# Will this change to a Trainium2 kernel pass its check?

The kernel runs 3 model parts in a row (persimmon, moonl, qwen317) on the 8 cores of one Trainium2 chip. It is written with Tile and Bass and kept as a source tree under src/, which a build step joins into one file. The check builds it, runs it in the instruction-level simulator with the race detector on, and compares the outputs with a reference. The source before the change passes.

## The change

~~~diff
--- a/src/common/consts.py
+++ b/src/common/consts.py
@@ -24,7 +24,7 @@
         return lambda: ctx.nc.vector.tensor_copy(self.vec[:, first : first + count], self.raw[:, first : first + count])
     def first(self, ctx):
         nc = ctx.nc
-        self.widen_first = self._load(ctx, FIRST, "scalar")
+        self.widen_first = self._load(ctx, FIRST, "gpsimd")
         nc.scalar.preload_act_table_set("natural_log_exp_and_others")
         nc.gpsimd.memset(self.ident[:], 1.0)
         nc.gpsimd.affine_select(self.ident[:], self.ident[:], pattern=[[-1, P]], compare_op=ALU.is_equal,
--- a/src/common/exchange.py
+++ b/src/common/exchange.py
@@ -26,24 +26,27 @@
 def scatter(ctx, stream, out, in_, pattern="R p S f -> S p R f", **sizes):
     with Exchange(ctx, [out], stream) as ex:
         return ex.scatter(out, in_, pattern, **sizes)
-def publish(ctx, n, mine, tiles, behind):
-    tc, nc = ctx.tc, ctx.nc
-    whole = nc.dram_tensor(f"whole_{n}", [tiles, CORES, OWN, mine.shape[-1]], BF)
-    flat = whole[:, :, :, :].rearrange("i r j f -> (i r j) f")
-    with tc.collective(replica_groups=GROUP, shared_outs=[flat], sems=1, stream=f"publish_{n}") as cc:
+def to_rank0(ctx, stream, slot, mine, whole, behind=None, then=lambda: None):
+    tc = ctx.tc
+    with tc.collective(replica_groups=GROUP, shared_outs=[whole], sems=1, stream=stream) as cc:
         (got,) = cc.sems
         for arm in tc.SwitchCoreId([mybir.EngineType.Pool], n=128):
             rank = arm.logical % CORES
-            own = whole[:, rank, :, :].rearrange("i j f -> (i j) f") if tiles == 1 else whole[:, rank, :, :]
             if rank:
                 peer = get_cc_xor_peer_info(arm.logical, rank)
-                send = cc.remote_dma(own, mine, remote_sem=got, pid=peer.peer_pid, routing_id=peer.peer_routing_id,
+                send = cc.remote_dma(slot(rank), mine, remote_sem=got, pid=peer.peer_pid, routing_id=peer.peer_routing_id,
                                      dma_engine_mask=peer.peer_dma_mask)
             else:
                 total = sum(bin(get_cc_xor_peer_info(arm.logical + r, r).peer_dma_mask).count("1") for r in range(1, CORES))
-                cc.wait_entry_barrier(synchronizes=[flat])
-                send = nc.gpsimd.dma_start(out=own, in_=mine)
-                cc.wait_inc(got, total, acquire=[flat])
-                nc.gpsimd.dma_start(out=ctx.outs[n][:, :], in_=flat)
-            order.after(ctx, send, behind, "the weights go first")
+                cc.wait_entry_barrier(synchronizes=[whole])
+                send = ctx.nc.gpsimd.dma_start(out=slot(0), in_=mine)
+                cc.wait_inc(got, total, acquire=[whole])
+                then()
+            if behind is not None:
+                order.after(ctx, send, behind, "others have the DMA engines")
+def publish(ctx, n, mine, tiles, behind):
+    whole = ctx.nc.dram_tensor(f"whole_{n}", [tiles, CORES, OWN, mine.shape[-1]], BF)
+    flat = whole[:, :, :, :].rearrange("i r j f -> (i r j) f")
+    to_rank0(ctx, f"publish_{n}", lambda rank: whole[:, rank, :, :], mine, flat, behind,
+             lambda: ctx.nc.gpsimd.dma_start(out=ctx.outs[n][:, :], in_=flat))
 
--- a/src/common/places.py
+++ b/src/common/places.py
@@ -5,7 +5,7 @@
 CONST = {
     "ident": _const(0, 256), "mask": _const(256, 256), "ones": _const(512, 256), "pick": _const(768, 32),
     "vec": _const(800, 480), "eps": (32 / 1024, 1280 / 1024, 1312 / 1024), "own16": _const(1344, 32), "own": _const(1376, 192),
-    "source": _const(9248, 256), "vec_rows": _const(1632, 256), "vec_raw": _const(1888, 256), "pick_i": _const(2848, 1152),
+    "source": _const(9248, 64), "vec_rows": _const(1632, 256), "vec_raw": _const(1888, 256), "pick_i": _const(2848, 1152),
     "stats": (160 / 1024, *((2144 + 160 * i) / 1024 for i in range(4))),
     "rows": _const(4000, 4096),
     "x_own": _const(8096, 4096),
@@ -38,14 +38,14 @@
     "m_qT": (2, A + 10), "m_rot": (1.5, A + 12), "m_t1": (3, A + 13.5), "m_t2": (3, W + 121.5), "m_rotT": (1, W + 124.5),
     "m_qL": (5.75, A + 32), "m_p": (1.25, A + 56, A + 57.25, A + 58.5), "m_pT": (2, A + 18, A + 20), "m_mixL": (5.75, A + 24),
     "m_mixT": (2, A + 30), "m_one": (1 / 32, *(A + 55 + i / 32 for i in range(16))), "m_sq": (1, A + 38),
-    "m_x3": (6, A + 32), "m_n3": (3, A + 39), "m_h3": (2, A + 42), "m_h3_all": (5, *(W + 88.5 + 5 * k for k in range(3))),
+    "m_x3": (6, A + 32), "m_n3": (3, A + 39), "m_h3": (2, A + 42), "m_h3_all": (15, W + 88.5),
     "m_hid": (5, A + 44), "m_th": (1.25, A + 10, A + 11.25), "m_gate": (1.25, A + 12.5, A + 13.75),
     "m_part": (3, A + 55, A + 58), "m_arrived": (3, A, A + 3, A + 6, A + 16, A + 19), "m_y1": (3, W + 116),
 }
 QWEN = {
     "k_past": (4, W + 106.5, W + 110.5, W + 84, A + 10), "v_past": (16, W),
     "kT": (8, W + 16, A + 24), "q_w_qkv": (16, W + 60), "q_w_o": (8, W + 76),
-    "q_sums": (1 / 32, A + 61), "q_sq": (1, A + 22.5), "q_n": (4, W + 119), "q_n_all": (4, W + 24), "q_x_all": (3, W + 28),
+    "q_sums": (1 / 32, A + 61), "q_sq": (1, A + 22.5), "q_n": (4, W + 119), "q_hT_own": (0.5, W + 123), "q_hT": (4, W + 24),
     "q_h": (4, W + 31), "q_part": (1, W + 35), "q_arrived": (8, W + 36), "q_y2": (1, W + 44), "q_one": (0.125, W + 45),
     "q_qk": (1, W + 45.125), "q_u": (1, W + 46.125), "q_t": (1, W + 47.125), "q_sq2": (1, W + 48.125), "q_qkv": (0.75, W + 49.125),
     "q_qm": (1, W + 50), "q_p": (1, W + 51), "q_pT": (1, W + 52), "q_dot": (0.5, W + 53), "q_fresh": (0.0625, W + 53.5),
--- a/src/moonl/attention.py
+++ b/src/moonl/attention.py
@@ -32,13 +32,14 @@
     plan.mixL = ctx.tile("m_mixL", [P, c.LT, 2, c.PAIRS, c.MY_TOKENS], BF)
     one_bank, two_banks = Banks(ctx, "m_s", [0, 1, 2, 3]), Banks(ctx, "m_s2", [0, 2])
     ps_t, ps_m, waiting, pTs = Banks(ctx, "m_pT", [4, 5]), Banks(ctx, "m_mix", [6, 7]), [], {}
-    def finish():
+    def turn_next():
         i, par, p = waiting.pop(0)
         if i not in pTs:
             pTs[i] = ctx.tile("m_pT", [P, c.TILES, 2, c.ROWS], BF)
         turn_p(ctx, i, par, p, pTs[i], ps_t)
         if par:
-            mix(ctx, plan, i, pTs[i], ps_m)
+            turned.append(i)
+    turned = []
     with ctx.tc.manual_schedule(engines={mybir.EngineType.PE}):
         for i in ORDER:
             n = 128 * (i + 1)
@@ -47,10 +48,18 @@
                 p, one = ctx.tile("m_p", [c.ROWS, c.TOKENS], BF), ctx.tile("m_one", [P, 8], F32)
                 softmax.rows(ctx, p[:, :n], s[:, :n], one[: c.ROWS, :], ctx.nc.vector)
                 waiting.append((i, par, p))
+                if turned:
+                    t = turned.pop(0)
+                    mix(ctx, plan, t, pTs[t], ps_m)
                 if len(waiting) > BEHIND:
-                    finish()
+                    turn_next()
         while waiting:
-            finish()
+            turn_next()
+            if turned and len(waiting) % 2:
+                t = turned.pop(0)
+                mix(ctx, plan, t, pTs[t], ps_m)
+        for t in turned:
+            mix(ctx, plan, t, pTs[t], ps_m)
 def lift(ctx, plan):
     nc, n = ctx.nc, c.MY_TOKENS
     plan.mixT, ring = ctx.tile("m_mixT", [P, c.HEADS, n], BF), Banks(ctx, "m_lift", [0, 2])
--- a/src/moonl/oproj.py
+++ b/src/moonl/oproj.py
@@ -3,7 +3,7 @@
 from src.common.exchange import Exchange
 from src.common.types import ACT, AX, BF, CORES, F32, P
 from src.moonl import config as c
-STEP = 4
+CHUNKS = (2, 4, 6)
 def project(ctx, plan):
     nc, n, one = ctx.nc, c.MY_TOKENS, ctx.tile("m_one", [P, 8], F32)
     ring = Banks(ctx, "m_x3", [4, 5, 6])
@@ -26,10 +26,11 @@
         nc.vector.tensor_scalar_mul(rows[:, 512 * k : 512 * k + 512], y[:], one[:n, 4:5])
     for k, y in enumerate(ys):
         nc.scalar.copy(plan.x3[:, 512 * k : 512 * k + 512], y[:])
-    own = ctx.tile("m_h3", [P, c.KT * n], BF)
-    turn.with_gain(ctx, Banks(ctx, "m_turn3", [0, 1]), rows, lambda k: own[:, k * n : k * n + n], "moonl_g_m", step=STEP)
-    plan.hg = [ctx.tile("m_h3_all", [P, CORES, STEP * n], BF) for _ in range(c.KT // STEP)]
-    with Exchange(ctx, [h[:] for h in plan.hg], "m_norm") as ex:
-        for k, h in enumerate(plan.hg):
-            plan.hg_arrived = ex.gather(h[:], own[:, k * STEP * n : (k + 1) * STEP * n])
+    own, whole = ctx.tile("m_h3", [P, c.KT * n], BF), ctx.tile("m_h3_all", [P, CORES * c.KT * n], BF)
+    turn.with_gain(ctx, Banks(ctx, "m_turn3", [0, 1]), rows, lambda k: own[:, k * n : k * n + n], "moonl_g_m", step=2)
+    cuts = [sum(CHUNKS[:k]) for k in range(len(CHUNKS) + 1)]
+    plan.hg = [(lo, hi, whole[:, CORES * n * lo : CORES * n * hi].rearrange("p (r f) -> p r f", r=CORES)) for lo, hi in zip(cuts, cuts[1:])]
+    with Exchange(ctx, [h for _, _, h in plan.hg], "m_norm") as ex:
+        for lo, hi, h in plan.hg:
+            plan.hg_arrived = ex.gather(h, own[:, lo * n : hi * n])
 
--- a/src/moonl/up.py
+++ b/src/moonl/up.py
@@ -1,7 +1,6 @@
 from src.common.arena import Banks
 from src.common.types import ACT, ALU, BF, CORES, F32, OWN, P
 from src.moonl import config as c
-from src.moonl.oproj import STEP
 def finish(ctx, plan, m, half, gate, up):
     nc, n = ctx.nc, c.MY_TOKENS
     th, g = ctx.tile("m_th", [P, 4, n], F32), ctx.tile("m_gate", [P, 4, n], F32)
@@ -19,12 +18,11 @@
         step = 1 if m == 0 else len(plan.hg)
         for first in range(0, len(plan.hg), step):
             for (half, part), y in ys.items():
-                for chunk in range(first, first + step):
-                    h4 = plan.hg[chunk][:].rearrange("p r (k t) -> p r k t", t=n)
-                    for k in range(STEP):
-                        kt = STEP * chunk + k
-                        nc.tensor.matmul(y[:], plan.w_gu[:, part, kt, 128 * m : 128 * m + 128], h4[:, 4 * half : 4 * half + 4, k, :],
-                                         start=kt == 0, stop=kt == c.KT - 1)
+                for lo, hi, h in plan.hg[first : first + step]:
+                    h4 = h.rearrange("p r (k t) -> p r k t", t=n)
+                    for k in range(lo, hi):
+                        nc.tensor.matmul(y[:], plan.w_gu[:, part, k, 128 * m : 128 * m + 128], h4[:, 4 * half : 4 * half + 4, k - lo, :],
+                                         start=k == 0, stop=k == c.KT - 1)
         for half in range(2):
             finish(ctx, plan, m, half, ys[half, 0], ys[half, 1])
 
--- a/src/persimmon/attention.py
+++ b/src/persimmon/attention.py
@@ -52,8 +52,8 @@
         normed[0] = ln1.rows(ctx, plan, 0)
         for half, on in enumerate(("act", "dve")):
             ln1.transpose(ctx, plan, 0, normed[0], half, early, on)
-        order.behind(ctx, ctx.const.widen_first(), plan.last_norm, "DVE takes the first tile ahead of the vectors")
         ln1.share_moments(ctx, plan)
+        order.behind(ctx, ctx.const.widen_first(), plan.own_moments, "DVE takes the moments ahead of the vectors")
         qkv.bias_rows(ctx, plan, Banks(ctx, "bias", [6, 7]))
         qkv.scale_weights(ctx, plan)
         for i in range(AHEAD):
@@ -90,9 +90,12 @@
                     normed[ahead + 1] = ln1.rows(ctx, plan, ahead + 1)
                 if len(turned_p) > (0 if project else 1):
                     mix_next()
+                if i >= c.TILES - 2 and h % 2:
+                    begin_next.pop(0)()
         while waiting or turned_p:
             if waiting:
                 turn_next()
             mix_next()
-        begin_next()
+        for begin in begin_next:
+            begin()
 
--- a/src/persimmon/heads.py
+++ b/src/persimmon/heads.py
@@ -5,25 +5,26 @@
 def load_tables(ctx, plan):
     plan.cs, plan.gains = ctx.tile("cs", [P, c.TILES, 2, c.ROT], BF), ctx.tile("gains", [P, 2, c.HEAD], BF)
     for n, name in enumerate(("cos", "sin")):
-        small(ctx, plan.cs[:, :, n, :], ctx.ins[f"persimmon_{name}"].rearrange("(i p) d -> p i d", p=P))
+        small(ctx, plan.cs[:, :, n, :], ctx.ins[f"persimmon_{name}"].rearrange("(i p) d -> p i d", p=P), "gpsimd")
     for n, name in enumerate(("g_qn", "g_kn")):
-        small(ctx, plan.gains[:, n, :], ctx.ins[f"persimmon_{name}"].unsqueeze(0).broadcast_to([P, c.HEAD]))
+        small(ctx, plan.gains[:, n, :], ctx.ins[f"persimmon_{name}"].unsqueeze(0).broadcast_to([P, c.HEAD]), "gpsimd")
 def tables(ctx, plan):
     nc, cs, gains = ctx.nc, plan.cs, plan.gains
     plan.table = ctx.tile("table", [P, c.TILES, 2, c.HEAD], F32)
     plan.swing = ctx.tile("swing", [P, c.TILES, 2, 2 * c.ROT], F32)
-    first = []
+    all_ops = []
     for n, factor in enumerate((c.SCALE, 1.0)):
         g = lambda a, b: gains[:, n, a:b].unsqueeze(1).broadcast_to([P, c.TILES, b - a])
         full, swing = plan.table[:, :, n, :], plan.swing[:, :, n, :]
         for half in range(2):
             lo, hi = 16 * half, 16 * half + 16
-            first.append(nc.vector.scalar_tensor_tensor(full[:, :, lo:hi], cs[:, :, 0, :], factor, g(lo, hi), ALU.mult, ALU.mult))
+            all_ops.append(nc.vector.scalar_tensor_tensor(full[:, :, lo:hi], cs[:, :, 0, :], factor, g(lo, hi), ALU.mult, ALU.mult))
             other = 16 - lo
-            nc.vector.scalar_tensor_tensor(swing[:, :, lo:hi], cs[:, :, 1, :], factor * (2 * half - 1), g(other, other + 16),
-                                           ALU.mult, ALU.mult)
-        nc.vector.tensor_scalar_mul(full[:, :, 32:], g(32, 64), factor)
-    order.behind(ctx, first[0], plan.last_norm, "DVE takes the norm ahead of the tables")
+            all_ops.append(nc.vector.scalar_tensor_tensor(swing[:, :, lo:hi], cs[:, :, 1, :], factor * (2 * half - 1),
+                                                          g(other, other + 16), ALU.mult, ALU.mult))
+        all_ops.append(nc.vector.tensor_scalar_mul(full[:, :, 32:], g(32, 64), factor))
+    for op in all_ops:
+        order.behind(ctx, op, plan.last_norm, "DVE takes the norm ahead of the tables")
 def norm_and_turn(ctx, plan, i, qk):
     nc = ctx.nc
     sq, qn, one = ctx.tile("sq", [P, 512], F32), ctx.tile("qn", [P, 512], F32), ctx.tile("stats", [P, 40], F32)
--- a/src/persimmon/ln1.py
+++ b/src/persimmon/ln1.py
@@ -5,11 +5,12 @@
     n, st = x.shape[0], ctx.tile("stats", [P, 40], F32)
     per, mv = st[:, 0:24].rearrange("p (a b) -> p a b", b=6), st[:n, 24:26]
     norms.moments(ctx, [x[:, 512 * k : 512 * k + 512] for k in range(4)], n, per, mv)
-    ctx.nc.vector.tensor_copy(out[:, 0:1], mv[:, 0:1])
+    last = ctx.nc.vector.tensor_copy(out[:, 0:1], mv[:, 0:1])
     norms.inverse_root(ctx, out[:, 1:2], mv[:, 1:2], c.EPS)
+    return last
 def share_moments(ctx, plan):
     own = ctx.tile("moments", [c.MY_TOKENS, 2], F32)
-    moments(ctx, plan.x, own)
+    plan.own_moments = moments(ctx, plan.x, own)
     plan.moments = ctx.tile("all_moments", [P, c.TILES, 2], F32)
     exchange.gather(ctx, "moments", plan.moments[:], own[:], "R (i j) f -> S (R j) i f", j=OWN)
 def rows(ctx, plan, i):
--- a/src/persimmon/loads.py
+++ b/src/persimmon/loads.py
@@ -7,10 +7,10 @@
         plan.xs[i] = ctx.tile("x", [P, c.WIDTH], BF)
         ctx.stream.load(plan.xs[i][:], ctx.ins["persimmon_x"][128 * i : 128 * i + 128, :])
 def own_rows(ctx, plan):
-    pid = ctx.nc.gpsimd.partition_id()
+    pid = ctx.nc.scalar.partition_id()
     plan.x = ctx.tile("x_own", [c.MY_TOKENS, c.WIDTH], BF)
     for i in range(c.TILES):
-        small(ctx, plan.x[OWN * i : OWN * i + OWN, :], ctx.ins["persimmon_x"][bass.ds(pid * OWN + 128 * i, OWN), :], "gpsimd")
+        small(ctx, plan.x[OWN * i : OWN * i + OWN, :], ctx.ins["persimmon_x"][bass.ds(pid * OWN + 128 * i, OWN), :])
 def qkv(ctx, plan, names):
     if "q" in names:
         plan.w_in = ctx.tile("w_qkv_in", [P, 3, c.KT, c.MY_COLS], BF)
--- a/src/persimmon/oproj.py
+++ b/src/persimmon/oproj.py
@@ -3,13 +3,15 @@
 from src.common.types import BF, CORES, F32, P
 from src.persimmon import config as c
 def begin(ctx, plan):
-    nc, n = ctx.nc, c.MY_TOKENS
-    ring = Banks(ctx, "x1_ps", [0, 1, 2, 3])
-    plan.x1_ps = [ring.next([n, 512], F32) for _ in range(4)]
-    for a, y in enumerate(plan.x1_ps):
-        cols = slice(512 * a, 512 * a + 512)
-        nc.tensor.matmul(y[:], ctx.const.ones[32:33, :n], plan.rows[32:33, cols], start=True, stop=False)
-        nc.tensor.matmul(y[:], ctx.const.ident[:n, :n], plan.x[:, cols], start=False, stop=False)
+    ring, plan.x1_ps = Banks(ctx, "x1_ps", [0, 1, 2, 3]), []
+    return [lambda a=a, step=step: _begin(ctx, plan, ring, a, step) for a in range(4) for step in range(2)]
+def _begin(ctx, plan, ring, a, step):
+    n, cols = c.MY_TOKENS, slice(512 * a, 512 * a + 512)
+    if step == 0:
+        plan.x1_ps.append(ring.next([n, 512], F32))
+        ctx.nc.tensor.matmul(plan.x1_ps[a][:], ctx.const.ones[32:33, :n], plan.rows[32:33, cols], start=True, stop=False)
+    else:
+        ctx.nc.tensor.matmul(plan.x1_ps[a][:], ctx.const.ident[:n, :n], plan.x[:, cols], start=False, stop=False)
 def run(ctx, plan):
     n, got = c.MY_TOKENS, ctx.tile("mix_in", [P, CORES, c.PAIRS * c.MY_TOKENS], BF)
     exchange.scatter(ctx, "mix", got[:], plan.send[:].rearrange("p s a i j -> p s (a i j)"))
--- a/src/persimmon/qkv.py
+++ b/src/persimmon/qkv.py
@@ -1,10 +1,11 @@
-from src.common import evac, turn
+from src.common import evac, order, turn
 from src.common.types import BF, F32, P
 from src.persimmon import config as c
 def scale_weights(ctx, plan):
     plan.w_qkv = ctx.tile("w_qkv", [P, 3, c.KT, c.MY_COLS], BF)
     for k in range(c.KT):
-        ctx.nc.vector.tensor_scalar_mul(plan.w_qkv[:, :, k, :], plan.w_in[:, :, k, :], ctx.const.col("persimmon_g_a", k))
+        mul = ctx.nc.vector.tensor_scalar_mul(plan.w_qkv[:, :, k, :], plan.w_in[:, :, k, :], ctx.const.col("persimmon_g_a", k))
+        order.behind(ctx, mul, plan.own_moments, "DVE takes the own moments first")
 def bias_rows(ctx, plan, ring):
     nc = ctx.nc
     col = ctx.tile("b_col", [P, c.KT, 32], BF)
--- a/src/qwen317/loads.py
+++ b/src/qwen317/loads.py
@@ -1,3 +1,4 @@
+import concourse.bass as bass
 from src.common import evac, order
 from src.common.arena import Banks
 from src.common.stream import small
@@ -31,15 +32,16 @@
         evac.copy(ctx, plan.kT[quarter // 2][:, at : at + 2, :], ps[:])
 def masks(ctx, plan):
     g = ctx.nc.gpsimd
-    plan.of_batch, plan.source = ctx.tile("of_batch", [P, c.BATCH, c.PAIR], BF), ctx.tile("source", [P, c.ROWS], BF)
+    plan.of_batch, plan.source = ctx.tile("of_batch", [P, c.BATCH, c.PAIR], BF), ctx.tile("source", [P, c.PAIR], BF)
     plan.own_row, plan.head = ctx.tile("own_row", [P, c.PAIR], BF), ctx.tile("head", [P, 2], F32)
     def where(tile, pattern, base, row, op=ALU.is_equal, fill=0.0):
         g.affine_select(tile, tile, pattern=pattern, compare_op=op, fill=fill, base=base, channel_multiplier=row)
     g.memset(plan.of_batch[:], 1.0)
     for d in range(c.HEADS_A_KEY):
         where(plan.of_batch[:, :, 16 * d : 16 * d + 16], [[1, 16], [-1, 16]], 0, 0)
-    g.memset(plan.source[:], 1.0)
-    where(plan.source[:], [[0, c.ROWS // 16], [-1, 16]], -OWN * c.SOURCE, 1)
+    g.memset(plan.source[:], 0.0)
+    pid, rows = ctx.nc.sync.partition_id(), slice(OWN * c.SOURCE, OWN * c.SOURCE + OWN)
+    ctx.stream.load(plan.source[64:80, :OWN], ctx.const.ident[rows, bass.ds(pid * OWN, OWN)])
     g.memset(plan.own_row[:], 0.0)
     by_four = plan.own_row[:].rearrange("p (d e f) -> p d e f", d=2, f=4)
     for n in range(c.GROUPS):
--- a/src/qwen317/out.py
+++ b/src/qwen317/out.py
@@ -2,22 +2,25 @@
 from src.common.arena import Banks
 from src.common.types import BF, CORES, F32, P
 from src.qwen317 import config as c
+from src.qwen317.take import OWN
+def begin(ctx, plan, y1):
+    plan.part_ps, plan.parts = Banks(ctx, "q_o", [4]).next([P, 512], F32), ctx.tile("q_arrived", [P, CORES, 512], BF)
+    ctx.nc.gpsimd.memset(plan.parts[:], 0.0)
+    for a in range(4):
+        lo = 512 * a % c.BEFORE
+        ctx.nc.tensor.matmul(plan.part_ps[32 * a : 32 * a + 32, :], plan.source[OWN, :], y1[OWN, lo : lo + 512], start=True, stop=False)
 def run(ctx, plan):
-    nc = ctx.nc
-    ps = Banks(ctx, "q_o", [4]).next([P, 512], F32)
+    nc, ps = ctx.nc, plan.part_ps
     for d in range(2):
         for a in range(4):
             nc.tensor.matmul(ps[32 * a : 32 * a + 32, :], plan.mix[:, 16 * d : 16 * d + 32], plan.w_o[:, d, 512 * a : 512 * a + 512],
-                             start=d == 0, stop=d == 1)
-    part, got = ctx.tile("q_part", [P, 512], BF), ctx.tile("q_arrived", [P, CORES, 512], BF)
+                             start=False, stop=d == 1)
+    part = ctx.tile("q_part", [P, 512], BF)
     nc.scalar.copy(part[:], ps[:])
+    exchange.to_rank0(ctx, "out", lambda r: plan.parts[:, r, :], part[:], plan.parts[:])
     y = Banks(ctx, "q_y2", [0]).next([P, 512], F32)
-    for a in range(4):
-        lo = 512 * a % c.BEFORE
-        nc.tensor.matmul(y[32 * a : 32 * a + 32, :], plan.source[:, :32], plan.x[:, lo : lo + 512], start=True, stop=False)
-    exchange.gather(ctx, "out", got[:], part[:])
     for r in range(CORES):
-        nc.tensor.matmul(y[:], ctx.const.ident[:], got[:, r, :], start=False, stop=r == CORES - 1)
+        nc.tensor.matmul(y[:], ctx.const.ident[:], plan.parts[:, r, :], start=r == 0, stop=r == CORES - 1)
     y2 = ctx.tile("q_y2", [P, 512], BF)
     nc.vector.tensor_copy(y2[:], y[:])
     for a in range(4):
--- a/src/qwen317/take.py
+++ b/src/qwen317/take.py
@@ -1,7 +1,6 @@
-from src.common import norms
+from src.common import exchange, norms
 from src.common.arena import Banks
-from src.common.exchange import Exchange
-from src.common.types import ACT, ALU, BF, F32, P
+from src.common.types import ACT, ALU, BF, CORES, F32, P
 from src.qwen317 import config as c
 OWN = slice(64, 80)
 def squares(ctx, plan, y1, a):
@@ -17,19 +16,16 @@
     n = ctx.tile("q_n", [P, c.WIDTH], BF)
     nc.vector.tensor_scalar_mul(n[OWN, : c.BEFORE], y1[OWN, :], s[OWN, 5:6])
     nc.vector.tensor_copy(n[OWN, c.BEFORE :], n[OWN, : c.WIDTH - c.BEFORE])
-    plan.n, plan.x = ctx.tile("q_n_all", [P, c.WIDTH], BF), ctx.tile("q_x_all", [P, c.BEFORE], BF)
-    with Exchange(ctx, [plan.n[:], plan.x[:]], "take") as ex:
-        ex.gather(plan.n[:], n[OWN, :], "R j f -> S (R j) f")
-        plan.x_arrived = ex.gather(plan.x[:], y1[OWN, :], "R j f -> S (R j) f")
-def turn(ctx, plan):
-    plan.h, ring = ctx.tile("q_h", [P, c.KT, c.ROWS], BF), Banks(ctx, "q_hT", [0, 1, 2, 3])
-    spread = plan.n[:].rearrange("t (p k) -> t k p", k=c.KT)
-    for k in range(0, c.KT, 4):
-        ps = ring.next([P, 4, c.ROWS], F32)
-        for a in range(4):
-            ctx.nc.tensor.matmul(ps[:, a, :], spread[:, k + a, :], plan.source[:], start=True, stop=True)
-        if k % 8:
-            ctx.nc.vector.tensor_copy(plan.h[:, k : k + 4, :], ps[:])
-        else:
-            ctx.nc.scalar.copy(plan.h[:, k : k + 4, :], ps[:])
+    spread, ps = n[OWN, :].rearrange("t (p k) -> t k p", k=c.KT), Banks(ctx, "q_hT", [7]).next([P, c.KT, c.BATCH], BF)
+    for k in range(c.KT):
+        nc.tensor.transpose(ps[:, k, :], spread[:, k, :], ctx.const.ident[OWN, OWN])
+    own, plan.hT = ctx.tile("q_hT_own", [P, c.KT * c.BATCH], BF), ctx.tile("q_hT", [P, CORES, c.KT * c.BATCH], BF)
+    nc.vector.tensor_copy(own[:], ps[:].rearrange("p k b -> p (k b)"))
+    plan.arrived = exchange.gather(ctx, "take", plan.hT[:], own[:])
+def copies(ctx, plan):
+    plan.h = ctx.tile("q_h", [P, c.KT, c.ROWS], BF)
+    got = plan.hT[:, c.SOURCE, :].rearrange("p (k b) -> p k b", b=c.BATCH)
+    for lo, engine in ((0, ctx.nc.vector.tensor_copy), (8, ctx.nc.scalar.copy)):
+        out = plan.h[:, lo : lo + 8, :].rearrange("p k (r b) -> p k r b", b=c.BATCH)
+        engine(out, got[:, lo : lo + 8, :].unsqueeze(2).broadcast_to([P, 8, c.ROWS // c.BATCH, c.BATCH]))
 
--- a/src/schedule.py
+++ b/src/schedule.py
@@ -27,7 +27,7 @@
     loads.biases(ctx, plan)
     ctx.const.rest(ctx)
     loads.o(ctx, plan)
-    attention.run(ctx, plan, lambda: oproj.begin(ctx, plan))
+    attention.run(ctx, plan, oproj.begin(ctx, plan))
     loads.up(ctx, plan)
     loads.down(ctx, plan)
     m_loads.tables(ctx, after)
@@ -76,10 +76,11 @@
     exchange.publish(ctx, 0, plan.y0[:], p.TILES, plan.hg_arrived)
     m_down.run(ctx, plan, lambda a: take.squares(ctx, after, plan.y, a), lambda: take.send(ctx, after, plan.y))
 def qwen(ctx, before, plan):
-    take.turn(ctx, plan)
+    out.begin(ctx, plan, before.y)
+    take.copies(ctx, plan)
     ps = q_heads.project(ctx, plan)
     q_heads.norm_and_turn(ctx, plan, ps)
-    exchange.publish(ctx, 1, before.y[:], m.TILES, plan.x_arrived)
+    exchange.publish(ctx, 1, before.y[:], m.TILES, plan.arrived)
     q_attention.run(ctx, plan)
     out.run(ctx, plan)
 def run(ctx):
~~~

## Review

In src/common/places.py the diff shrinks source, joins the three slots of m_h3_all into one, adds q_hT_own and q_hT, and drops q_n_all and q_x_all. Which byte ranges do these and their neighbours hold in the table before the change?

~~~text
$ cat -n src/common/places.py | sed -n '1,75p'
1	SBUF_KB = 207.5
2	W, A = 16.5, 145.0
3	def _const(byte, size):
4	    return (size / 1024, byte / 1024)
5	CONST = {
6	    "ident": _const(0, 256), "mask": _const(256, 256), "ones": _const(512, 256), "pick": _const(768, 32),
7	    "vec": _const(800, 480), "eps": (32 / 1024, 1280 / 1024, 1312 / 1024), "own16": _const(1344, 32), "own": _const(1376, 192),
8	    "source": _const(9248, 256), "vec_rows": _const(1632, 256), "vec_raw": _const(1888, 256), "pick_i": _const(2848, 1152),
9	    "stats": (160 / 1024, *((2144 + 160 * i) / 1024 for i in range(4))),
10	    "rows": _const(4000, 4096),
11	    "x_own": _const(8096, 4096),
12	    "q_raw": _const(8096, 1024), "own_row": _const(9120, 64), "head": _const(9184, 32), "head_block": _const(9216, 32),
13	    "table": _const(12192, 3072), "swing": _const(15264, 1536),
14	    "m_turn_k": _const(12192, 512), "m_turn_q": _const(12704, 512), "m_cs": _const(13216, 256),
15	    "q_table": _const(13472, 2048), "of_batch": _const(15520, 1024),
16	}
17	PERSIMMON = {
18	    "w_qkv_in": (24, W + 24), "w_qkv": (24, W),
19	    "w_o": (16, *(W + 24 + 16 * a for a in range(4))),
20	    "w_up": (16, *(W + 88.5 + 16 * m for m in range(2))),
21	    "w_down": (8, W, W + 8, W + 16, W + 120.5),
22	    "h": (24, A), "b_qkv": (1.5, A + 59.5), "bias": (1.5, W + 124.5), "moments": (1 / 32, W + 126), "first_moments": (1 / 32, W + 126.125), "all_moments": (1 / 16, W + 126.25), "b_col": (1, W + 126.5),
23	    "x": (4, *(W + 88.5 + 4 * i for i in range(6))), "n1": (4, *(W + 112.5 + 4 * i for i in range(3))),
24	    "qkT": (6, A + 24), "v": (3, A + 30), "sq": (2, A + 33, A + 35), "qn": (2, A + 37, A + 39), "turned": (1, A + 41, A + 42),
25	    "tmp": (2, A + 43, A + 45), "p": (1.5, A + 47, A + 48.5, A + 50), "pT": (1.5, A + 51.5, A + 53, A + 54.5),
26	    "one": (1 / 32, *(A + 56 + i / 32 for i in range(16))), "mix_out": (3, A + 56.5), "mix_in": (3, A + 59.5),
27	    "cs": (0.5, A + 33), "gains": (0.5, A + 35),
28	    "x1": (8, A + 24), "n2": (4, A + 32), "h2": (3, A + 36), "h2_all": (24, A),
29	    "hid": (12, A + 39), "relu": (1.5, A + 51, A + 52.5, A + 54), "y0": (4, A + 51),
30	    "part": (6, A + 56, A + 32), "arrived": (6, *(A + 6 * a for a in range(4))),
31	}
32	MOONL = {
33	    "m_w_q": (54, W + 24), "m_w_kv": (10.5, W + 78),
34	    "m_w_lift": (18, W + 88.5), "m_w_kT": (9, W + 106.5),
35	    "m_w_o": (12, W, W + 12, A + 39),
36	    "m_w_gu": (24, W + 24), "m_w_down": (12, W + 48),
37	    "m_n1": (3, W + 115.5), "m_h": (2, W + 118.5), "m_lat_own": (1, W + 120.5), "m_lat": (5, A), "m_latT": (5, A + 5),
38	    "m_qT": (2, A + 10), "m_rot": (1.5, A + 12), "m_t1": (3, A + 13.5), "m_t2": (3, W + 121.5), "m_rotT": (1, W + 124.5),
39	    "m_qL": (5.75, A + 32), "m_p": (1.25, A + 56, A + 57.25, A + 58.5), "m_pT": (2, A + 18, A + 20), "m_mixL": (5.75, A + 24),
40	    "m_mixT": (2, A + 30), "m_one": (1 / 32, *(A + 55 + i / 32 for i in range(16))), "m_sq": (1, A + 38),
41	    "m_x3": (6, A + 32), "m_n3": (3, A + 39), "m_h3": (2, A + 42), "m_h3_all": (5, *(W + 88.5 + 5 * k for k in range(3))),
42	    "m_hid": (5, A + 44), "m_th": (1.25, A + 10, A + 11.25), "m_gate": (1.25, A + 12.5, A + 13.75),
43	    "m_part": (3, A + 55, A + 58), "m_arrived": (3, A, A + 3, A + 6, A + 16, A + 19), "m_y1": (3, W + 116),
44	}
45	QWEN = {
46	    "k_past": (4, W + 106.5, W + 110.5, W + 84, A + 10), "v_past": (16, W),
47	    "kT": (8, W + 16, A + 24), "q_w_qkv": (16, W + 60), "q_w_o": (8, W + 76),
48	    "q_sums": (1 / 32, A + 61), "q_sq": (1, A + 22.5), "q_n": (4, W + 119), "q_n_all": (4, W + 24), "q_x_all": (3, W + 28),
49	    "q_h": (4, W + 31), "q_part": (1, W + 35), "q_arrived": (8, W + 36), "q_y2": (1, W + 44), "q_one": (0.125, W + 45),
50	    "q_qk": (1, W + 45.125), "q_u": (1, W + 46.125), "q_t": (1, W + 47.125), "q_sq2": (1, W + 48.125), "q_qkv": (0.75, W + 49.125),
51	    "q_qm": (1, W + 50), "q_p": (1, W + 51), "q_pT": (1, W + 52), "q_dot": (0.5, W + 53), "q_fresh": (0.0625, W + 53.5),
52	    "q_mix": (0.125, W + 53.625),
53	}
54	PLACES = CONST | PERSIMMON | MOONL | QWEN
~~~

src/common/places.py line 8 puts source at byte 9248, inside x_own (8096 to 12192) of line 11; q_hT (W+24) and q_arrived (W+36) lie over m_w_gu of line 36, which runs from W+24 to W+48. How does ctx.tile place such overlapping tiles, and what orders a new owner of bytes or of a PSUM bank in src/common/arena.py, imported by the diff?

~~~text
$ cat -n src/common/arena.py | sed -n '1,70p'
1	from contextlib import ExitStack
2	from src.common.places import PLACES, SBUF_KB
3	KB = 1024
4	BANK = 2 * KB
5	SIZE = {"bfloat16": 2, "float32": 4}
6	class Arena:
7	    def __init__(self, tc):
8	        self.stack, self.count, self.turns = ExitStack(), 0, {}
9	        self.sb = self.stack.enter_context(tc.sbuf_pool(name="arena", bufs=1))
10	        self.ps = self.stack.enter_context(tc.psum_pool(name="banks", bufs=1))
11	    def _tag(self, name):
12	        self.count += 1
13	        return f"{name}_{self.count}"
14	    def tile(self, name, shape, dtype):
15	        size, *slots = PLACES[name]
16	        turn = self.turns[name] = self.turns.get(name, -1) + 1
17	        offset, need = int(slots[turn % len(slots)] * KB), SIZE[dtype.name]
18	        for n in shape[1:]:
19	            need *= n
20	        assert need <= size * KB and offset + need <= SBUF_KB * KB and offset % 32 == 0, (name, need, size, offset)
21	        return self.sb.tile(shape, dtype, name=name, tag=self._tag(name), offset=offset)
22	    def bank(self, name, shape, dtype, bank):
23	        return self.ps.tile(shape, dtype, name=name, tag=self._tag(name), offset=bank * BANK)
24	    def close(self):
25	        self.stack.close()
26	class Banks:
27	    def __init__(self, ctx, name, banks):
28	        self.mem, self.name, self.banks, self.turn = ctx.mem, name, list(banks), 0
29	    def next(self, shape, dtype):
30	        bank = self.banks[self.turn % len(self.banks)]
31	        self.turn += 1
32	        return self.mem.bank(self.name, shape, dtype, bank)
~~~

src/common/arena.py lines 20-21 hand each tile a fixed offset after a size check and leave ordering of overlapping tiles to the pool of Tile. In which order does src/schedule.py call masks, take.send, the publishes and the Qwen layer, and how long do the earlier owners live?

~~~text
$ cat -n src/schedule.py | sed -n '1,80p'
1	from src.common import exchange
2	from src.common.arena import Banks
3	from src.moonl import attention as m_attention
4	from src.moonl import config as m
5	from src.moonl import down as m_down
6	from src.moonl import latent
7	from src.moonl import loads as m_loads
8	from src.moonl import oproj as m_oproj
9	from src.moonl import query
10	from src.moonl import up as m_up
11	from src.moonl.plan import Plan as Moonl
12	from src.persimmon import attention, down, heads, ln1, ln2, loads, oproj, up
13	from src.persimmon import config as p
14	from src.persimmon.plan import Plan as Persimmon
15	from src.qwen317 import attention as q_attention
16	from src.qwen317 import heads as q_heads
17	from src.qwen317 import loads as q_loads
18	from src.qwen317 import out, take
19	from src.qwen317.plan import Plan as Qwen
20	def persimmon(ctx, plan, after):
21	    loads.x(ctx, plan, (0,))
22	    loads.qkv(ctx, plan, "qkv")
23	    loads.x(ctx, plan, (1, 2, 3, 4, 5))
24	    ctx.const.first(ctx)
25	    heads.load_tables(ctx, plan)
26	    loads.own_rows(ctx, plan)
27	    loads.biases(ctx, plan)
28	    ctx.const.rest(ctx)
29	    loads.o(ctx, plan)
30	    attention.run(ctx, plan, lambda: oproj.begin(ctx, plan))
31	    loads.up(ctx, plan)
32	    loads.down(ctx, plan)
33	    m_loads.tables(ctx, after)
34	    oproj.run(ctx, plan)
35	    ctx.const.blocks(ctx)
36	    ln2.run(ctx, plan)
37	    ctx.stream.hold(plan.hg_arrived)
38	    m_loads.q(ctx, after)
39	    up.run(ctx, plan)
40	    m_loads.lift(ctx, after)
41	    return down.run(ctx, plan, lambda a: moonl_begins(ctx, plan, after, a), lambda a: load_ahead(ctx, plan, after, a))
42	def load_ahead(ctx, before, plan, a):
43	    if a:
44	        ctx.stream.hold(before.sent[a])
45	        m_loads.o(ctx, plan, a - 1)
46	    if a == 1:
47	        m_loads.turn_lift(ctx, plan)
48	def moonl_begins(ctx, before, plan, a):
49	    plan.y0 = before.y
50	    if a < latent.CHUNKS:
51	        latent.squares(ctx, plan, a)
52	    if a == latent.CHUNKS - 1:
53	        latent.norm(ctx, plan)
54	def moonl(ctx, plan, after, finish_before):
55	    latent.turn_own(ctx, plan)
56	    latent.project(ctx, plan)
57	    query.run(ctx, plan)
58	    finish_before()
59	    ctx.stream.hold(plan.lat_arrived)
60	    keys = [q_loads.keys(ctx, quarter) for quarter in range(4)]
61	    m_loads.mlp(ctx, plan)
62	    q_loads.weights(ctx, after)
63	    latent.turn_all(ctx, plan)
64	    m_attention.run(ctx, plan)
65	    m_attention.lift(ctx, plan)
66	    m_oproj.run(ctx, plan)
67	    ring = Banks(ctx, "kT", [2, 3])
68	    for quarter in range(4):
69	        q_loads.turn_keys(ctx, after, quarter, keys[quarter], ring)
70	    ctx.stream.hold(plan.hg_arrived)
71	    q_loads.values(ctx, after)
72	    q_loads.masks(ctx, after)
73	    q_loads.tables(ctx, after)
74	    m_up.run(ctx, plan)
75	    q_loads.gain(ctx, after, plan.hg_arrived)
76	    exchange.publish(ctx, 0, plan.y0[:], p.TILES, plan.hg_arrived)
77	    m_down.run(ctx, plan, lambda a: take.squares(ctx, after, plan.y, a), lambda: take.send(ctx, after, plan.y))
78	def qwen(ctx, before, plan):
79	    take.turn(ctx, plan)
80	    ps = q_heads.project(ctx, plan)
~~~

The diff lets out.begin use partitions 64 to 80 of source and of y1, and take.copies fill h for heads.project. Which columns of h and which rows does project in src/qwen317/heads.py expect, and which PSUM banks does it take beside bank 4 held by out.begin?

~~~text
$ cat -n src/qwen317/heads.py | sed -n '1,60p'
1	from src.common import norms
2	from src.common.arena import Banks
3	from src.common.types import ACT, ALU, BF, F32
4	from src.qwen317 import config as c
5	def project(ctx, plan):
6	    ps = Banks(ctx, "q_qkv", [4]).next([c.ROWS, 4, c.HEAD], F32)
7	    for k in range(c.KT):
8	        ctx.nc.tensor.matmul(ps[:], plan.h[:, k, :], plan.w_qkv[:, k, :], start=k == 0, stop=k == c.KT - 1)
9	    return ps
10	def norm_and_turn(ctx, plan, ps):
11	    nc = ctx.nc
12	    one = plan.one = ctx.tile("q_one", [c.ROWS, 32], F32)
13	    qk, u, t, sq = (ctx.tile(name, [c.ROWS, 2, c.HEAD], F32) for name in ("q_qk", "q_u", "q_t", "q_sq2"))
14	    plan.qkv = ctx.tile("q_qkv", [c.ROWS, 3, c.HEAD], BF)
15	    nc.vector.tensor_scalar_mul(u[:, 0, :], ps[:, 1, :], plan.head[:, 1:2])
16	    nc.vector.scalar_tensor_tensor(qk[:, 0, :], ps[:, 0, :], plan.head[:, 0:1], u[:, 0, :], ALU.mult, ALU.add)
17	    nc.scalar.copy(qk[:, 1, :], ps[:, 2, :])
18	    for n in range(2):
19	        nc.scalar.activation(sq[:, n, :], qk[:, n, :], ACT.Square, accum_out=one[:, n : n + 1])
20	    norms.inverse_root(ctx, one[:, 2:4], one[:, 0:2], c.EPS, 1.0 / c.HEAD)
21	    nc.scalar.copy(plan.qkv[:, 2, :], ps[:, 3, :])
22	    nc.vector.tensor_tensor(u[:], qk[:], plan.table[:, :, 0, :], ALU.mult)
23	    for lo, other in ((0, 64), (64, 0)):
24	        nc.vector.tensor_tensor(t[:, :, lo : lo + 64], qk[:, :, other : other + 64], plan.table[:, :, 1, lo : lo + 64], ALU.mult)
25	    nc.vector.tensor_tensor(u[:], u[:], t[:], ALU.add)
26	    for n in range(2):
27	        nc.vector.tensor_scalar_mul(plan.qkv[:, n, :], u[:, n, :], one[:, 2 + n : 3 + n])
~~~

src/qwen317/heads.py line 6 takes PSUM bank 4 for q_qkv, and the diff has out.begin take bank 4 for q_o earlier, with out.run accumulating into it later; in the diff of src/schedule.py, project follows out.begin and take.copies. Open hazards: that bank, source inside x_own, q_arrived over m_w_gu, the count in to_rank0. What does lib/concourse do when a tile at an explicit offset overlaps a live one?

~~~text
$ grep -rnE 'offset.*overlap|overlap.*(tile|release|offset)|use.after|released tile|deadlock|Deadlock|already released|stale' lib/concourse
(library or docs, not printed)
~~~

No result of lib/concourse has been weighed yet; this looks at the written rules beside it. Which pages of docs say what a pool of Tile does when a tile with a fixed offset is allocated over one that is still in use?

~~~text
$ grep -rnE 'offset=|overlap|deadlock|released|use after' docs
(library or docs, not printed)
~~~

The docs search pointed to docs/trainium-docs/programming-models/02-tile.md lines 48-65, where overlapping offset tiles are said to get waits at the first write. What happens there to a later access of the earlier tile, which is the case of q_o (out.begin, then out.run) and q_qkv in bank 4?

~~~text
$ cat -n docs/trainium-docs/programming-models/02-tile.md | sed -n '44,70p'
(library or docs, not printed)
~~~

Question carried on: bank 4 of q_o is decided by who is placed in it between out.begin and out.run. Which banks do the rings of the Qwen layer under src/qwen317 take, and is project of heads.py the sole taker of bank 4?

~~~text
$ grep -rnE 'Banks\(' src
src/qwen317/attention.py:7:    ps = Banks(ctx, "q_qT", [5]).next([P, c.ROWS], BF)
src/qwen317/attention.py:11:    s = Banks(ctx, "q_s", [6]).next([c.ROWS, c.PAST], F32)
src/qwen317/attention.py:33:    ps, pT = Banks(ctx, "q_pT", [7]).next([P, c.ST, c.ROWS], BF), ctx.tile("q_pT", [P, c.ST, c.ROWS], BF)
src/qwen317/attention.py:37:    out = Banks(ctx, "q_mix", [5]).next([P, 2, c.BATCH], F32)
src/qwen317/take.py:25:    plan.h, ring = ctx.tile("q_h", [P, c.KT, c.ROWS], BF), Banks(ctx, "q_hT", [0, 1, 2, 3])
src/qwen317/heads.py:6:    ps = Banks(ctx, "q_qkv", [4]).next([c.ROWS, 4, c.HEAD], F32)
src/qwen317/out.py:7:    ps = Banks(ctx, "q_o", [4]).next([P, 512], F32)
src/qwen317/out.py:14:    y = Banks(ctx, "q_y2", [0]).next([P, 512], F32)
src/moonl/latent.py:22:    turn.with_gain(ctx, Banks(ctx, "m_turn", [6, 7]), plan.n1, lambda k: plan.h[:, k, :], "moonl_g_a")
src/moonl/latent.py:25:    ps = Banks(ctx, "m_kv", [0]).next([n, c.LAT + c.ROT], F32)
src/moonl/latent.py:39:    plan.latT, ring = ctx.tile("m_latT", [P, c.LT + 1, c.TOKENS], BF), Banks(ctx, "m_latT", [6, 7])
src/moonl/down.py:30:    ring, sums = Banks(ctx, "m_down", [0, 1, 2, 3]), Banks(ctx, "m_sum", [4, 5, 6])
src/moonl/query.py:7:    plan.qT, ring = ctx.tile("m_qT", [P, c.HEADS, n], BF), Banks(ctx, "m_q", [4, 5])
src/moonl/query.py:16:    rot, ring = ctx.tile("m_rot", [n, c.HEADS, c.ROT], BF), Banks(ctx, "m_rot", [1, 2])
src/moonl/query.py:26:    ps = Banks(ctx, "m_rotT", [3]).next([P, c.PAIRS, n], BF)
src/moonl/query.py:32:    plan.qL, ring = ctx.tile("m_qL", [P, c.LT, c.TILES, 2, c.PAIRS, 16], BF), Banks(ctx, "m_qL", [0, 1, 2, 4, 5])
src/moonl/up.py:16:    plan.hid, ring = ctx.tile("m_hid", [P, c.HT, c.TILES, CORES, OWN], BF), Banks(ctx, "m_gu", [2, 3, 4, 5, 6, 7])
src/moonl/attention.py:33:    one_bank, two_banks = Banks(ctx, "m_s", [0, 1, 2, 3]), Banks(ctx, "m_s2", [0, 2])
src/moonl/attention.py:34:    ps_t, ps_m, waiting, pTs = Banks(ctx, "m_pT", [4, 5]), Banks(ctx, "m_mix", [6, 7]), [], {}
src/moonl/attention.py:56:    plan.mixT, ring = ctx.tile("m_mixT", [P, c.HEADS, n], BF), Banks(ctx, "m_lift", [0, 2])
src/moonl/loads.py:40:    plan.w_kT, ring = ctx.tile("m_w_kT", [P, c.HEADS, c.LAT], BF), Banks(ctx, "m_kT", [6, 7])
src/moonl/oproj.py:9:    ring = Banks(ctx, "m_x3", [4, 5, 6])
src/moonl/oproj.py:30:    turn.with_gain(ctx, Banks(ctx, "m_turn3", [0, 1]), rows, lambda k: own[:, k * n : k * n + n], "moonl_g_m", step=STEP)
src/schedule.py:67:    ring = Banks(ctx, "kT", [2, 3])
src/persimmon/down.py:31:    ring, sums = Banks(ctx, "down", [0, 1, 2, 3]), Banks(ctx, "sum", [4, 5])
src/persimmon/ln2.py:27:    own, ring = ctx.tile("h2", [P, c.KT * n], BF), Banks(ctx, "turn2", [6, 7])
src/persimmon/up.py:16:    ring = Banks(ctx, "up", [0, 1, 2, 3, 4, 5])
src/persimmon/attention.py:33:    ps_qk, ps_v, ps_t, ps_m = (Banks(ctx, name, [bank]) for name, bank in (("qk", 0), ("v", 1), ("turn", 6), ("mix", 7)))
src/persimmon/attention.py:34:    one_bank, two_banks, ps_ln = Banks(ctx, "s", [2, 3, 4]), Banks(ctx, "s2", [2, 4]), Banks(ctx, "ln1", [5])
src/persimmon/attention.py:35:    early, waiting, turned_p, turned, normed = Banks(ctx, "ln1", [2, 3, 4, 5]), [], [], {}, {}
src/persimmon/attention.py:57:        qkv.bias_rows(ctx, plan, Banks(ctx, "bias", [6, 7]))
src/persimmon/oproj.py:7:    ring = Banks(ctx, "x1_ps", [0, 1, 2, 3])
~~~

The docs say the first write of an offset tile waits for the last use of tiles written earlier on its bytes, and the grep shows bank 4 in src/qwen317 taken by heads.py:6 and out.py:7. To make that a cycle, mix must depend on q_qkv: where does src/qwen317/attention.py build plan.mix, and from which reads of plan.qkv?

~~~text
$ cat -n src/qwen317/attention.py | sed -n '1,60p'
1	from src.common import evac
2	from src.common.arena import Banks
3	from src.common.types import ACT, ALU, AX, BF, F32, P
4	from src.qwen317 import config as c
5	def scores(ctx, plan):
6	    nc, one = ctx.nc, plan.one
7	    ps = Banks(ctx, "q_qT", [5]).next([P, c.ROWS], BF)
8	    nc.tensor.transpose(ps[:], plan.qkv[:, 0, :], ctx.const.ident[:])
9	    qm = ctx.tile("q_qm", [P, c.BATCH, c.PAIR], BF)
10	    nc.vector.tensor_tensor(qm[:], ps[:, : c.PAIR].unsqueeze(1).broadcast_to([P, c.BATCH, c.PAIR]), plan.of_batch[:], ALU.mult)
11	    s = Banks(ctx, "q_s", [6]).next([c.ROWS, c.PAST], F32)
12	    for b in range(c.BATCH):
13	        g = b % c.GROUPS
14	        nc.tensor.matmul(s[32 * g : 32 * g + 32, :], qm[:, b, :], plan.kT[b // 8][:, b % 8, :], start=b < c.GROUPS,
15	                         stop=b >= c.BATCH - c.GROUPS)
16	    dot = ctx.tile("q_dot", [c.ROWS, c.HEAD], F32)
17	    nc.vector.tensor_tensor(dot[:], plan.qkv[:, 0, :], plan.qkv[:, 1, :], ALU.mult)
18	    nc.vector.reduce_sum(one[:, 12:13], dot[:], axis=AX.X)
19	    return s
20	def softmax(ctx, plan, s):
21	    nc, one = ctx.nc, plan.one
22	    plan.p, plan.fresh = ctx.tile("q_p", [c.ROWS, c.PAST], BF), ctx.tile("q_fresh", [c.ROWS, c.PAIR], BF)
23	    nc.vector.reduce_max(one[:, 13:14], s[:], axis=AX.X)
24	    nc.vector.tensor_scalar(one[:, 14:15], one[:, 13:14], one[:, 12:13], -1.0, ALU.max, ALU.mult)
25	    nc.scalar.activation(plan.p[:], s[:], ACT.Exp, bias=one[:, 14:15], scale=1.0, accum_out=one[:, 15:16])
26	    nc.scalar.activation(one[:, 16:17], one[:, 12:13], ACT.Exp, bias=one[:, 14:15], scale=1.0)
27	    nc.vector.tensor_tensor(one[:, 17:18], one[:, 15:16], one[:, 16:17], ALU.add)
28	    nc.vector.reciprocal(one[:, 18:19], one[:, 17:18])
29	    nc.vector.tensor_scalar_mul(plan.p[:], plan.p[:], one[:, 18:19])
30	    nc.vector.tensor_scalar(plan.fresh[:], plan.own_row[:], one[:, 16:17], one[:, 18:19], ALU.mult, ALU.mult)
31	def mix(ctx, plan):
32	    nc = ctx.nc
33	    ps, pT = Banks(ctx, "q_pT", [7]).next([P, c.ST, c.ROWS], BF), ctx.tile("q_pT", [P, c.ST, c.ROWS], BF)
34	    for k in range(c.ST):
35	        nc.tensor.transpose(ps[:, k, :], plan.p[:, 128 * k : 128 * k + 128], ctx.const.ident[:])
36	    evac.copy(ctx, pT[:], ps[:])
37	    out = Banks(ctx, "q_mix", [5]).next([P, 2, c.BATCH], F32)
38	    nc.tensor.matmul(out[:].rearrange("p d b -> p (d b)"), plan.qkv[:, 2, :], plan.fresh[:], start=True, stop=False)
39	    by_head = pT[:].rearrange("p k (g d b) -> p k g d b", g=c.GROUPS, d=2)
40	    for b in range(c.BATCH):
41	        for k in range(c.ST):
42	            nc.tensor.matmul(out[:, :, b], plan.v_past[:, b, k, :], by_head[:, k, b % c.GROUPS, :, b], start=False,
43	                             stop=b == c.BATCH - 1 and k == c.ST - 1)
44	    plan.mix = ctx.tile("q_mix", [P, 3 * c.BATCH], BF)
45	    nc.gpsimd.memset(plan.mix[:, c.PAIR :], 0.0)
46	    evac.copy(ctx, plan.mix[:, : c.PAIR], out[:].rearrange("p d b -> p (d b)"))
47	def run(ctx, plan):
48	    s = scores(ctx, plan)
49	    softmax(ctx, plan, s)
50	    mix(ctx, plan)
~~~

A second PSUM hazard comes from the diff and the bank grep: x1_ps takes banks 0 to 3 while the rings of lines 33-34 in src/persimmon/attention.py use banks 0 to 7. Which scores, projections and transposes come after the early begin steps, and on which banks?

~~~text
$ cat -n src/persimmon/attention.py | sed -n '1,80p'
1	from concourse import mybir
2	from src.common import evac, order, softmax, turn
3	from src.common.arena import Banks
4	from src.common.types import BF, CORES, F32, P
5	from src.persimmon import config as c
6	from src.persimmon import heads, ln1, qkv
7	BEHIND, AHEAD = 2, 2
8	def scores(ctx, plan, i, h, ring):
9	    nc, n = ctx.nc, 128 * (i + 1)
10	    pair, lo = h // 2, 64 * (h % 2)
11	    q = plan.qkT[lo : lo + 64, pair, 128 * i : 128 * i + 128]
12	    s = ring.next([P, max(n, 512)], F32)
13	    for a in range(0, n, 512):
14	        b = min(a + 512, n)
15	        nc.tensor.matmul(s[:, a:b], q, plan.qkT[lo : lo + 64, c.PAIRS + pair, a:b], start=True, stop=b < n)
16	    nc.tensor.matmul(s[:, n - 128 : n], ctx.const.ident[:], ctx.const.mask[:], start=False, stop=True)
17	    return s
18	def turn_p(ctx, i, p, ps_t):
19	    ps, pT = ps_t.next([P, c.TILES, P], BF), ctx.tile("pT", [P, c.TILES, P], BF)
20	    turn.blocks(ctx, ps, p, 0, i + 1)
21	    evac.copy(ctx, pT[:, : i + 1, :], ps[:, : i + 1, :], on="act")
22	    return pT
23	def mix(ctx, plan, i, h, pT, out):
24	    lo = 64 * (h % 2)
25	    for k in range(i + 1):
26	        ctx.nc.tensor.matmul(out[lo : lo + 64, :], plan.v[:, k, 64 * h : 64 * h + 64], pT[:, k, :], start=k == 0, stop=k == i)
27	def run(ctx, plan, begin_next):
28	    nc = ctx.nc
29	    plan.qkT = ctx.tile("qkT", [P, 2 * c.PAIRS, c.TOKENS], BF)
30	    plan.v = ctx.tile("v", [P, c.TILES, c.MY_COLS], BF)
31	    plan.send = ctx.tile("mix_out", [P, CORES, c.PAIRS, c.TILES, 16], BF)
32	    plan.h = ctx.tile("h", [P, c.KT, c.TOKENS], BF)
33	    ps_qk, ps_v, ps_t, ps_m = (Banks(ctx, name, [bank]) for name, bank in (("qk", 0), ("v", 1), ("turn", 6), ("mix", 7)))
34	    one_bank, two_banks, ps_ln = Banks(ctx, "s", [2, 3, 4]), Banks(ctx, "s2", [2, 4]), Banks(ctx, "ln1", [5])
35	    early, waiting, turned_p, turned, normed = Banks(ctx, "ln1", [2, 3, 4, 5]), [], [], {}, {}
36	    def turn_next():
37	        i, h, p = waiting.pop(0)
38	        turned_p.append((i, h, turn_p(ctx, i, p, ps_t)))
39	    def mix_next():
40	        i, h, pT = turned_p.pop(0)
41	        if h % 2 == 0:
42	            plan.out = ps_m.next([P, P], F32)
43	        mix(ctx, plan, i, h, pT, plan.out)
44	        if h % 2:
45	            evac.copy(ctx, plan.send[:, :, h // 2, i, :], plan.out[:].rearrange("p (s j) -> p s j", j=16), on="dve")
46	    def after_quarter(project, n):
47	        if n == 1:
48	            turned[project.i] = heads.norm_and_turn(ctx, plan, project.i, project.qk)
49	        if n == 3:
50	            evac.copy(ctx, plan.v[:, project.i, :], project.v[:, 0, :], on="act")
51	    with ctx.tc.manual_schedule(engines={mybir.EngineType.PE}):
52	        normed[0] = ln1.rows(ctx, plan, 0)
53	        for half, on in enumerate(("act", "dve")):
54	            ln1.transpose(ctx, plan, 0, normed[0], half, early, on)
55	        order.behind(ctx, ctx.const.widen_first(), plan.last_norm, "DVE takes the first tile ahead of the vectors")
56	        ln1.share_moments(ctx, plan)
57	        qkv.bias_rows(ctx, plan, Banks(ctx, "bias", [6, 7]))
58	        qkv.scale_weights(ctx, plan)
59	        for i in range(AHEAD):
60	            project = qkv.Project(ctx, plan, i, ps_qk, ps_v)
61	            for n in range(4):
62	                project.quarter(n)
63	                if i:
64	                    after_quarter(project, n)
65	            normed[i + 1] = ln1.rows(ctx, plan, i + 1)
66	            if i == 0:
67	                heads.tables(ctx, plan)
68	                for n in range(4):
69	                    after_quarter(project, n)
70	            for half, on in enumerate(("act", "dve")):
71	                ln1.transpose(ctx, plan, i + 1, normed[i + 1], half, early, on)
72	        normed[AHEAD + 1] = ln1.rows(ctx, plan, AHEAD + 1)
73	        for i in range(c.TILES):
74	            qkv.transpose(ctx, plan, i, turned[i], ps_t)
75	            project = qkv.Project(ctx, plan, i + AHEAD, ps_qk, ps_v) if i + AHEAD < c.TILES else None
76	            for h in range(c.MY_HEADS):
77	                n, ahead = 128 * (i + 1), i + AHEAD + 1
78	                s = scores(ctx, plan, i, h, one_bank if n <= 512 else two_banks)
79	                p, one = ctx.tile("p", [P, c.TOKENS], BF), ctx.tile("one", [P, 4], F32)
80	                softmax.rows(ctx, p[:, :n], s[:, :n], one, nc.vector)
~~~

src/qwen317/attention.py lines 8, 17 and 38 read plan.qkv before line 44 forms plan.mix, so the bank 4 cycle stands on read lines. In src/persimmon/attention.py the early begin steps reach banks 0 and 1 or also bank 2, according to the head count: what is MY_HEADS in src/persimmon/config.py, named by its import?

~~~text
$ grep -rnE 'HEADS|TILES|PAIRS' src/persimmon/config.py
2:TOKENS, WIDTH, HEADS, HEAD, HIDDEN = 768, 2048, 32, 64, 8192
6:TILES = TOKENS // 128
8:MY_HEADS = HEADS // CORES
9:PAIRS = MY_HEADS // 2
10:MY_COLS = MY_HEADS * HEAD
11:MY_TOKENS = TILES * OWN
~~~

The head count follows from src/persimmon/config.py: HEADS // CORES. For to_rank0 the count and the receiving side remain open: what do the calls of cc.wait_inc, wait_entry_barrier and remote_sem in src show about who increments and who waits?

~~~text
$ grep -rnE 'wait_inc|wait_entry_barrier|remote_sem|tc\.collective|manual_schedule' src
src/moonl/attention.py:42:    with ctx.tc.manual_schedule(engines={mybir.EngineType.PE}):
src/common/exchange.py:8:        self.block = ctx.tc.collective(replica_groups=GROUP, shared_outs=outs, sems=len(outs), stream=stream)
src/common/exchange.py:17:        inc = cc.remote_dma_broadcast_einops(out, in_, remote_sem=sem, **pattern)
src/common/exchange.py:18:        return cc.wait_inc(sem, inc, acquire=[out])
src/common/exchange.py:33:    with tc.collective(replica_groups=GROUP, shared_outs=[flat], sems=1, stream=f"publish_{n}") as cc:
src/common/exchange.py:40:                send = cc.remote_dma(own, mine, remote_sem=got, pid=peer.peer_pid, routing_id=peer.peer_routing_id,
src/common/exchange.py:44:                cc.wait_entry_barrier(synchronizes=[flat])
src/common/exchange.py:46:                cc.wait_inc(got, total, acquire=[flat])
src/persimmon/down.py:36:    with Exchange(ctx, [t[:] for t in plan.arrived], "down") as ex, ctx.tc.manual_schedule(engines={mybir.EngineType.PE}):
src/persimmon/attention.py:51:    with ctx.tc.manual_schedule(engines={mybir.EngineType.PE}):
~~~

The grep of src/persimmon/config.py shows MY_HEADS as HEADS // CORES, 32 // 8 = 4, so Persimmon's early steps reach x1_ps in banks 0 and 1. The last grep lists the collectives' waits, but the receiving count of to_rank0 is still open. A remaining question is whether the check stops on the bank 4 cycle of q_o and q_qkv.

## Verdict

1. The change moves the residual matmuls of Qwen's output into out.begin, called before q_heads.project. They allocate q_o in PSUM bank 4 and write it with stop=False; out.run adds the rest and copies it out.
2. Before, src/qwen317/out.py:7 took bank 4 in out.run, after attention, when q_qkv was no longer needed.
3. Now src/qwen317/heads.py:6 takes bank 4 for q_qkv after out.begin has written q_o. src/common/arena.py:23 gives both the same offset. By Tile's documentation, the first write of an offset tile waits for the last use of tiles written earlier there. So the first matmul of q_qkv waits for scalar.copy of q_o in out.run.
4. That copy follows matmuls that read plan.mix. src/qwen317/attention.py:38 and 46 form mix from plan.qkv, which src/qwen317/heads.py:21 and 27 fill from q_qkv. The cycle closes; this weighs most.
5. Persimmon's x1_ps: 4 heads give two odd heads in each of the last two tiles, so four steps, a=0 and a=1, on banks 0 and 1. Scores use 2 to 5, turns 6, mixes 7; projections end at tile 3. No cycle there.
6. Still open: the PE order in Moonlight attention, the to_rank0 count, the zeroing of q_arrived before remote writes, the source load at bytes 9248 to 9312 inside x_own, and the DVE order hints. None would remove the cycle in steps 3 and 4.

Forecast: deadlock.

## The check

~~~text
tile_stack_persimmon_moonl_qwen317.py: 42 modules, 1414 lines
E   concourse.bass_interp.DeadlockException: Deadlock detected!
E   Tile q_qkv_3801 (needed by I-3802, InstMatmult from src/qwen317/heads.py:8) is waiting for a slot of tag 'q_qkv_580' of pool 'banks' (bufs=1); live tiles on the bytes of that tag's free slots: q_o_3791.
E   If tiles on the same bytes must be live at the same time, give one of them other bytes, for example with offset= or a larger ring window.
Core 0 deadlocked waiting for tile slot q_qkv_3801 (space=PSUM, bytes=262144, tag=Some("q_qkv_580_banks_98")) in I-3802
(cores stuck: [0]; every core's waits and its program are in check.log)
1 failed
~~~

## Finding the cause

The output confirms the forecast: q_qkv waits in bank 4 for q_o. Banks 1, 2 and 3 have no ring in src/qwen317 after out.begin. Which of them does src/moonl/down.py, whose ring m_down takes banks 0 to 3, use last, and does any of its work wait on the Qwen part?

~~~text
$ cat -n src/moonl/down.py | sed -n '1,60p'
1	from src.common import evac
2	from src.common.arena import Banks
3	from src.common.exchange import Exchange
4	from src.common.types import ALU, BF, F32, OWN, P
5	from src.moonl import config as c
6	ORDER = (4, 0, 1, 2, 3)
7	def tile(ctx, plan, i, ring):
8	    part = ctx.tile("m_part", [P, c.WIDTH], BF)
9	    for a in range(0, c.WIDTH, 512):
10	        y = ring.next([P, 512], F32)
11	        for k in range(c.HT):
12	            ctx.nc.tensor.matmul(y[:], plan.hid[:, k, i].rearrange("p r j -> p (r j)"), plan.w_down[:, k, a : a + 512],
13	                                 start=k == 0, stop=k == c.HT - 1)
14	        evac.copy(ctx, part[:, a : a + 512], y[:], 0.5)
15	    return part
16	def collect(ctx, plan, tiles, ring, done=None):
17	    n = c.MY_TOKENS
18	    lo, hi = OWN * min(tiles), OWN * (max(tiles) + 1)
19	    for a in range(0, c.WIDTH, 512):
20	        y = ring.next([n, 512], F32)
21	        for t, i in enumerate(tiles):
22	            ctx.nc.tensor.matmul(y[:], ctx.const.pick_i[:, i, :n], plan.arrived[i][:, a : a + 512], start=t == 0,
23	                                 stop=t == len(tiles) - 1)
24	        ctx.nc.vector.tensor_tensor(plan.y[lo:hi, a : a + 512], y[lo:hi, :], plan.x3[lo:hi, a : a + 512], ALU.add)
25	        if done:
26	            done(a // 512)
27	def run(ctx, plan, done, take):
28	    plan.arrived = {i: ctx.tile("m_arrived", [P, c.WIDTH], BF) for i in ORDER}
29	    plan.y = ctx.tile("m_y1", [c.MY_TOKENS, c.WIDTH], BF)
30	    ring, sums = Banks(ctx, "m_down", [0, 1, 2, 3]), Banks(ctx, "m_sum", [4, 5, 6])
31	    def send(ex, i, part):
32	        ex.scatter(plan.arrived[i][:], part[:], "R (S j) f -> S (R j) f", j=OWN)
33	    with Exchange(ctx, [plan.arrived[ORDER[0]][:]], "m_first") as ex:
34	        send(ex, ORDER[0], tile(ctx, plan, ORDER[0], ring))
35	    parts = [tile(ctx, plan, i, ring) for i in ORDER[1:3]]
36	    collect(ctx, plan, ORDER[:1], sums, done)
37	    take()
38	    with Exchange(ctx, [plan.arrived[i][:] for i in ORDER[1:]], "m_down") as ex:
39	        for n, i in enumerate(ORDER[1:]):
40	            send(ex, i, parts[n] if n < 2 else tile(ctx, plan, i, ring))
41	    collect(ctx, plan, ORDER[1:], sums)
~~~

The question of the down ring is asked of src/moonl/down.py. A patch could touch the allocation line of q_o: what do the changed begin and run in src/qwen317/out.py hold, and which of their tiles besides q_o stay live across q_heads.project?

~~~text
$ cat -n src/qwen317/out.py | sed -n '1,35p'
1	from src.common import exchange
2	from src.common.arena import Banks
3	from src.common.types import BF, CORES, F32, P
4	from src.qwen317 import config as c
5	from src.qwen317.take import OWN
6	def begin(ctx, plan, y1):
7	    plan.part_ps, plan.parts = Banks(ctx, "q_o", [4]).next([P, 512], F32), ctx.tile("q_arrived", [P, CORES, 512], BF)
8	    ctx.nc.gpsimd.memset(plan.parts[:], 0.0)
9	    for a in range(4):
10	        lo = 512 * a % c.BEFORE
11	        ctx.nc.tensor.matmul(plan.part_ps[32 * a : 32 * a + 32, :], plan.source[OWN, :], y1[OWN, lo : lo + 512], start=True, stop=False)
12	def run(ctx, plan):
13	    nc, ps = ctx.nc, plan.part_ps
14	    for d in range(2):
15	        for a in range(4):
16	            nc.tensor.matmul(ps[32 * a : 32 * a + 32, :], plan.mix[:, 16 * d : 16 * d + 32], plan.w_o[:, d, 512 * a : 512 * a + 512],
17	                             start=False, stop=d == 1)
18	    part = ctx.tile("q_part", [P, 512], BF)
19	    nc.scalar.copy(part[:], ps[:])
20	    exchange.to_rank0(ctx, "out", lambda r: plan.parts[:, r, :], part[:], plan.parts[:])
21	    y = Banks(ctx, "q_y2", [0]).next([P, 512], F32)
22	    for r in range(CORES):
23	        nc.tensor.matmul(y[:], ctx.const.ident[:], plan.parts[:, r, :], start=r == 0, stop=r == CORES - 1)
24	    y2 = ctx.tile("q_y2", [P, 512], BF)
25	    nc.vector.tensor_copy(y2[:], y[:])
26	    for a in range(4):
27	        (nc.sync, nc.scalar)[a % 2].dma_start(out=ctx.outs[2][:, 512 * a : 512 * a + 512], in_=y2[32 * a : 32 * a + 16, :])
~~~

src/moonl/down.py copies its m_down tiles out within its own layer, and the changed src/qwen317/out.py keeps q_o and parts live across q_heads.project, while source is read only in begin. Bank 3 has no taker in src/qwen317 after out.begin. The remaining question is whether the build then orders every tile and the run passes.

The message names q_qkv_3801, first needed by the matmul of src/qwen317/heads.py:8, waiting in pool banks for the live tile q_o_3791. The change added out.begin, which takes q_o in bank 4 at src/qwen317/out.py:7 and starts its accumulation at line 11. In program order q_heads.project follows and takes q_qkv in the same bank 4 at src/qwen317/heads.py:6. The last use of q_o is the copy at src/qwen317/out.py:19, after the matmuls of line 16 that read plan.mix. plan.mix is formed in src/qwen317/attention.py from plan.qkv, which heads.py fills from q_qkv. Thus q_qkv waits for q_o and q_o waits for q_qkv. The line that set it off is the early allocation at out.py:7, which kept the bank number of the old late one.

~~~diff
--- a/src/qwen317/out.py
+++ b/src/qwen317/out.py
@@ -4,7 +4,7 @@
 from src.qwen317 import config as c
 from src.qwen317.take import OWN
 def begin(ctx, plan, y1):
-    plan.part_ps, plan.parts = Banks(ctx, "q_o", [4]).next([P, 512], F32), ctx.tile("q_arrived", [P, CORES, 512], BF)
+    plan.part_ps, plan.parts = Banks(ctx, "q_o", [3]).next([P, 512], F32), ctx.tile("q_arrived", [P, CORES, 512], BF)
     ctx.nc.gpsimd.memset(plan.parts[:], 0.0)
     for a in range(4):
         lo = 512 * a % c.BEFORE
~~~

The build no longer stops at q_qkv, because bank 3 has no other taker between out.begin and out.run. The early residual matmuls stay early. The run on 8 cores likely passes; the parts of the change that were not followed to their end, such as the to_rank0 exchange, remain the main risk.

~~~text
tile_stack_persimmon_moonl_qwen317.py: 42 modules, 1414 lines
Relative error of output 0 in the simulator: 3.826e-03
Relative error of output 1 in the simulator: 5.262e-03
Relative error of output 2 in the simulator: 5.652e-03
1 passed
~~~

## Why

The change calls out.begin before q_heads.project. At src/qwen317/out.py:7 it placed q_o in PSUM bank 4, written by the matmuls of line 11 and used until the copy at line 19. The matmul of src/qwen317/heads.py:8 needed q_qkv in the same bank. That copy follows matmuls that read plan.mix, which src/qwen317/attention.py forms from plan.qkv, filled from q_qkv. This closed a cycle, and the build stopped with q_qkv_3801 waiting for the live tile q_o_3791. Moving only q_o to bank 3, with out.begin left early, made the check pass.

In these runs, sharing bank 4 held with q_o first written after the last use of q_qkv and failed with q_o written before q_qkv but finished from its results; with separate banks the early write held.

Read before the verdict: src/common/places.py:1-75, src/common/arena.py:1-70, src/schedule.py:1-80, src/qwen317/heads.py:1-60, docs/trainium-docs/programming-models/02-tile.md:44-70, src/qwen317/attention.py:1-60, src/persimmon/attention.py:1-80.
